# Will this change to a Trainium2 kernel pass its check?

The kernel runs 3 model parts in a row (starcoder3, gmlpb, pe) on the 8 cores of one Trainium2 chip. It is written with Tile and Bass and kept as a source tree under src/, which a build step joins into one file. The check builds it, runs it in the instruction-level simulator with the race detector on, and compares the outputs with a reference. The source before the change passes.

## The change

~~~diff
--- a/src/common/arena.py
+++ b/src/common/arena.py
@@ -7,7 +7,7 @@
     "turned": (2, 3),
     "mixed": 4,
     "beside": (5, 6, 7),
-    "first_norm": (0, 1, 2, 3),
+    "first_norm": (0, 1, 2, 3, 4),
     "queries": (0, 1, 2, 3, 4, 5),
     "rotation": (6, 7),
     "turn_a": (1, 2, 3),
--- a/src/common/attention.py
+++ b/src/common/attention.py
@@ -8,6 +8,7 @@
     def __init__(self, k, scores, weights, turned, banks, small):
         self.k, self.scores, self.weights, self.turned, self.banks, self.small = k, scores, weights, turned, banks, small
         self.count, self.out_credit, self.last = 0, {}, {}
+        self.outs = set()
     def begin(self, tile):
         k, width, keys = self.k, 128 * tile.n, tile.keys()
         scores = k.bank(self.scores.take(k.PE))[:, 0:width]
@@ -47,6 +48,7 @@
     def product(self, tile):
         k, pT = self.k, self.pT(tile)
         k.PE.wait(tile.ready, self.out_credit.get(tile.bank))
+        self.outs.add(tile.bank)
         for j in range(tile.n):
             last = k.pe.matmul(tile.out(), tile.value(j), pT[:, j, :], start=j == 0, stop=j == tile.n - 1)
         tile.done = k.PE.mark(last)
--- a/src/common/flip.py
+++ b/src/common/flip.py
@@ -13,10 +13,10 @@
     if on_act:
         return k.ACT.mark(k.act.activation(out, in_, ACT.Identity, bias=bias, scale=gain))
     return k.DVE.mark(k.dve.tensor_scalar(out, in_, gain, bias, OP.mult, OP.add))
-def turn_rows(k, own, n, blocks, ready, gain, bias, banks, on_act=False):
-    rows, bank = n.shape[0], banks.take(k.PE)
+def turn_rows(k, own, block, blocks, ready, gain, bias, banks, on_act=False):
+    rows, bank = own.shape[-1], banks.take(k.PE)
     k.PE.wait(ready)
-    view, turned = flip(k, bank, [n[:, b, :] for b in blocks], k.mem["ident"][:], rows)
+    view, turned = flip(k, bank, [block(b) for b in blocks], k.mem["ident"][:], rows)
     (k.ACT if on_act else k.DVE).wait(turned)
     for i, b in enumerate(blocks):
         point = affine_copy(k, on_act, own[:, i, :], view[:, i, :], gain(b), bias(b))
--- a/src/common/norm_rows.py
+++ b/src/common/norm_rows.py
@@ -1,11 +1,13 @@
 from src.common.kern import OP
 EPS = 1e-5
-def row_stats(k, x, stats, mv, ready=None, eps=EPS):
-    dve, (rows, width) = k.DVE, x.shape
-    n = width // 512
-    for i in range(n):
+def row_stats(k, pieces, stats, mv, ready=None, eps=EPS):
+    dve, n = k.DVE, len(pieces)
+    for i, piece in enumerate(pieces):
+        x = piece()
+        rows = x.shape[0]
         dve.wait(ready[i] if ready else None)
-        dve.mark(k.dve.bn_stats(stats[:rows, i, :], x[:, 512 * i : 512 * i + 512]))
+        last = k.dve.bn_stats(stats[:rows, i, :], x)
+    dve.mark(last)
     dve.wait_own()
     dve.mark(k.dve.bn_aggr(mv[:rows, :], stats[:rows, 0:n, :]))
     dve.wait_own()
@@ -14,14 +16,8 @@
     rows, cols = variance.shape
     k.POOL.wait(k.DVE.mark(k.dve.tensor_scalar(variance, variance, eps, None, OP.add)))
     return k.POOL.mark(k.pool.tensor_tensor(variance, variance, k.mem["minus_half"][:rows, :cols], OP.pow))
-def center_scale(k, out, x, mv, ready, pieces=1):
+def center_scale(k, out, x, mv, ready=None):
     k.DVE.wait(ready)
-    rows, width = x.shape
-    n = width // pieces
-    points = []
-    for i in range(pieces):
-        cols = slice(n * i, n * i + n)
-        args = mv[:rows, 0:1], mv[:rows, 1:2], OP.subtract, OP.mult
-        points.append(k.DVE.mark(k.dve.tensor_scalar(out[:, cols], x[:, cols], *args)))
-    return points
+    rows = x.shape[0]
+    return k.DVE.mark(k.dve.tensor_scalar(out, x, mv[:rows, 0:1], mv[:rows, 1:2], OP.subtract, OP.mult))
 
--- a/src/common/rows.py
+++ b/src/common/rows.py
@@ -1,10 +1,7 @@
 from concourse import bass
 P, OWN = 128, 16
-def own_rows(k, out, dram, tiles):
-    pairs = []
-    for n, t in enumerate(tiles):
-        pairs.append((out[OWN * n : OWN * n + OWN, :], dram[bass.ds(k.pid * OWN + P * t, OWN), :]))
-    return pairs
+def own_rows(k, dram, cols):
+    return dram.rearrange("(t q) f -> t q f", q=P)[:, bass.ds(k.pid * OWN, OWN), cols]
 def natural(by_core, first, n):
     cols = by_core[:, :, OWN * first : OWN * (first + n)]
     return cols.rearrange("q c (t p) -> q t c p", p=OWN)
--- a/src/common/setup.py
+++ b/src/common/setup.py
@@ -12,7 +12,8 @@
         at(f"vec{page}", [128, 128], F32, offset + 512 * page, ("start", "end"))
     at("small", [128, 64], F32, offset + 1024, ("start", "end"))
     at("minus_half", [128, 8], F32, offset + 1280, ("start", "end"))
-    return offset + 1312
+    at("scratch", [128, 8], F32, offset + 1312, ("start", "end"))
+    return offset + 1344
 def matrices(k):
     m = k.mem
     with section(k, "identity"):
@@ -37,6 +38,9 @@
         cols = k.vec.columns(name)
         point = k.ACT.mark(k.act.mul(cols, cols, factor))
     k.over(point, bank, f"vec{page}")
+def table(k, function):
+    with section(k, f"table_{function}"):
+        k.ACT.mark(k.act.activation(k.mem["scratch"][:, 0:1], k.mem["minus_half"][:, 0:1], function))
 def warm(k, n, name, bank=7):
     with section(k, f"warm_{name}"):
         for i in range(n):
--- a/src/common/weave.py
+++ b/src/common/weave.py
@@ -29,7 +29,6 @@
             next(it)
         att.over()
         banks.over(k)
-        for bank, point in att.out_credit.items():
-            k.over(point, bank)
-        k.over([(line, line.count, k.section_id) for line in (k.PE, k.ACT) if line.count], mix)
+        ends = [(line, line.count, k.section_id) for line in (k.PE, k.ACT) if line.count]
+        k.over(ends, mix, *(bank for bank in att.outs if bank in k.touched))
 
--- a/src/gmlpb/rows.py
+++ b/src/gmlpb/rows.py
@@ -7,15 +7,15 @@
 def stats(k, b, x):
     with section(k, f"gm_rowstats{b}"):
         small = k.mem["small"]
-        row_stats(k, x(), small[0:ROWS, 0:6].rearrange("p (n s) -> p n s", s=6), small[0:ROWS, 48:50])
+        row_stats(k, [x], small[0:ROWS, 0:6].rearrange("p (n s) -> p n s", s=6), small[0:ROWS, 48:50])
 def turn(k, b, x):
     m = k.mem
     with section(k, f"gm_turn{b}"):
         turns = Ring([0])
-        (ready,) = center_scale(k, m["gm_rows_n"][:], x(), m["small"][0:ROWS, 48:50], None)
+        ready = center_scale(k, m["gm_rows_n"][:], x(), m["small"][0:ROWS, 48:50])
         gain, bias = (lambda i: k.vec(f"gm_g_a{b}", i)), (lambda i: k.vec(f"gm_b_a{b}", i))
-        n = m["gm_rows_n"][:].rearrange("r (k p) -> r k p", p=128)
-        k.over(turn_rows(k, m["gm_h_own"], n, range(KT), ready, gain, bias, turns), "gm_h_own")
+        block = lambda i: m["gm_rows_n"][:, 128 * i : 128 * i + 128]
+        k.over(turn_rows(k, m["gm_h_own"], block, range(KT), ready, gain, bias, turns), "gm_h_own")
         turns.over(k)
 def add_bias(k, b, x):
     with section(k, f"gm_bias{b}"):
--- a/src/pe/enter.py
+++ b/src/pe/enter.py
@@ -6,17 +6,17 @@
     with section(k, "pe_stats"):
         small = k.mem["small"]
         stats_ = small[:, 0:6].rearrange("p (n s) -> p n s", s=6)
-        row_stats(k, k.mem["gm_y"][0:ROWS, :], stats_, small[:, 48:50])
+        row_stats(k, [lambda: k.mem["gm_y"][0:ROWS, :]], stats_, small[:, 48:50])
 def norm(k):
     m = k.mem
     with section(k, "pe_in"):
-        (ready,) = center_scale(k, m["pe_n"][:], m["gm_y"][0:ROWS, :], m["small"][:, 48:50], None)
+        ready = center_scale(k, m["pe_n"][:], m["gm_y"][0:ROWS, :], m["small"][:, 48:50])
         points, gain, bias = [], (lambda i: k.vec("pe_g_a", i)), (lambda i: k.vec("pe_b_a", i))
-        n, banks = m["pe_n"][:].rearrange("r (k p) -> r k p", p=P), Ring([0, 1])
+        block, banks = (lambda i: m["pe_n"][:, P * i : P * i + P]), Ring([0, 1])
         for half in range(2):
             own = m["pe_h_own"][:, 4 * half : 4 * half + 4, :]
             shifted = [(lambda i, f=f: f(4 * half + i)) for f in (gain, bias)]
-            points.append(turn_rows(k, own, n, range(4), ready, *shifted, banks, on_act=half == 1))
+            points.append(turn_rows(k, own, block, range(4), ready, *shifted, banks, on_act=half == 1))
         banks.over(k)
         k.over(points, "pe_h_own")
 def tables(k):
--- a/src/pe/layer.py
+++ b/src/pe/layer.py
@@ -1,15 +1,17 @@
 from src.common.exchange import meeting
+from src.common.kern import ACT
 from src.common.order import Ring, section
 from src.common.parts import Parts
 from src.common.root import LastOutput, Output
+from src.common.setup import table
 from src.gmlpb import rows
 from src.pe import attend, enter, loads, mlp, owned, qkv
 from src.pe.config import COLS, TILES
 def early_loads(k):
     k.stream.send([loads.tables(k), loads.w_qkv(k), loads.weights(k, "o")])
 def late_loads(k):
+    k.stream.send([loads.repeated(k, "pe_scales", ("ls_a", "ls_m")), loads.repeated(k, "pe_bias", ("b_o", "b_down"))])
     k.stream.send([loads.weights(k, "up"), loads.weights(k, "down")])
-    k.stream.send([loads.repeated(k, "pe_scales", ("ls_a", "ls_m")), loads.repeated(k, "pe_bias", ("b_o", "b_down"))])
 def send_parts(k, meet):
     for t in range(TILES):
         meet.scatter_rows(k.mem[f"pe_recv{t}"][:], k.mem[f"pe_part{t}"][:])
@@ -30,6 +32,7 @@
     k.rest.fill("pe_h")
     late_loads(k)
     qkv.run(k)
+    table(k, ACT.Exp)
     k.rest.fill("pe_qkv")
     recv = [m[f"pe_recv{t}"][:] for t in range(TILES)]
     high = [k.rest.output(range(2)), k.rest.output(range(2, 5))]
@@ -46,6 +49,7 @@
             owned.norm(k, ready, turns)
             sums.over(k)
             turns.over(k)
+        table(k, ACT.Gelu_apprx_tanh)
         meet.gather_turned(m["pe_h2"][:], m["pe_h2_own"])
         owned.base(k, 1, lambda cols: m["pe_x4"][:, cols])
         k.rest.fill("pe_h2")
--- a/src/pe/owned.py
+++ b/src/pe/owned.py
@@ -26,13 +26,15 @@
 def norm(k, ready, turns):
     m, small = k.mem, k.mem["small"]
     mv, last = small[:, 50:52], {}
-    rstd = row_stats(k, m["pe_x4"][:], small[:, 12:24].rearrange("p (n s) -> p n s", s=6), mv, ready)
-    scaled = center_scale(k, m["pe_n2"][:], m["pe_x4"][:], mv, rstd, pieces=2)
+    half = [lambda name, i=i: m[name][:, 512 * i : 512 * i + 512] for i in range(2)]
+    pieces = [lambda i=i: half[i]("pe_x4") for i in range(2)]
+    rstd = row_stats(k, pieces, small[:, 12:24].rearrange("p (n s) -> p n s", s=6), mv, ready)
+    scaled = [center_scale(k, half[i]("pe_n2"), half[i]("pe_x4"), mv, rstd) for i in range(2)]
     gain, bias = (lambda b: k.vec("pe_g_m", b)), (lambda b: k.vec("pe_b_m", b))
     for g in range(2):
         own, blocks = m["pe_h2_own"][:, 4 * g : 4 * g + 4, :], range(4 * g, 4 * g + 4)
-        n = m["pe_n2"][:].rearrange("r (k p) -> r k p", p=128)
-        point = turn_rows(k, own, n, blocks, scaled[g], gain, bias, turns, on_act=g == 1)
+        block = lambda b: m["pe_n2"][:, 128 * b : 128 * b + 128]
+        point = turn_rows(k, own, block, blocks, scaled[g], gain, bias, turns, on_act=g == 1)
         last[point[0]] = point
     k.over(list(last.values()), "pe_h2_own")
     assert KT == 8
--- a/src/starcoder3/config.py
+++ b/src/starcoder3/config.py
@@ -5,7 +5,10 @@
 KT = WIDTH // P
 TILES, WINDOW_TILES = 5, 4
 UP_BLOCKS = HIDDEN // CORES // P
-GROUPS = (5, 5, 7, 7)
+PIECE = 6
+PIECES = KT // PIECE
+GROUPS = (5, 5, 5, 5, 4)
+LAST = len(GROUPS) - 1
 HALF = KT // 2
 COLS = WIDTH // 512
 ROWS = 16 * TILES
@@ -18,6 +21,10 @@
         self.at = slice(first, first + n)
 A, B = Chunk("A", 0, 2), Chunk("B", 2, 3)
 CHUNKS = (A, B)
+def piece(rows, g):
+    return rows[:, P * PIECE * g : P * PIECE * (g + 1)]
+def block(rows, b):
+    return piece(rows, b // PIECE).rearrange("r (p j) -> r j p", j=PIECE)[:, b % PIECE, :]
 def group_of(groups):
     return [(g, i) for g, n in enumerate(groups) for i in range(n)]
 
--- a/src/starcoder3/layer.py
+++ b/src/starcoder3/layer.py
@@ -2,7 +2,8 @@
 from src.common.exchange import meeting
 from src.common.order import Ring, section
 from src.common.parts import Parts
-from src.common.setup import warm
+from src.common.kern import ACT
+from src.common.setup import table, warm
 from src.gmlpb import layer as gm_layer
 from src.gmlpb import loads as gm_loads
 from src.gmlpb import positions as gm_positions
@@ -10,9 +11,9 @@
 from src.gmlpb.config import OWN as GM_OWN
 from src.pe import loads as pe_loads
 from src.starcoder3 import attend, down, kv, ln1, loads, q, residual, up
-from src.starcoder3.config import A, B, COLS, TILES, UP_BLOCKS
+from src.starcoder3.config import A, B, COLS, LAST, TILES, UP_BLOCKS
 def first_loads(k):
-    k.stream.send([loads.rows(k)])
+    k.stream.send(loads.rows(k))
     k.side_stream.send([loads.affine(k), loads.vectors(k), loads.rotation(k), loads.bias_kv(k)])
     k.stream.send([load for g in range(4) for load in loads.w_kv(k, g)])
     k.stream.send([loads.w_q(k, g) for g in range(4)], max_dma_last_dim=768)
@@ -22,8 +23,9 @@
     k.stream.send([(name, dmas)] + gm_loads.biases(k))
 def queries(k):
     m = k.mem
-    with meeting(k, [m[f"sc_h{g}"][:] for g in range(4)] + [m["sc_k_raw"][:], m["sc_v"][:]]) as meet:
-        warm(k, 34, "start")
+    with meeting(k, [m[f"sc_h{g}"][:] for g in range(LAST + 1)] + [m["sc_k_raw"][:], m["sc_v"][:]]) as meet:
+        table(k, ACT.Exp)
+        warm(k, 28, "start")
         ln1.affine(k)
         ln1.run(k)
         ln1.send(k, meet)
@@ -31,7 +33,7 @@
         kv.send(k, meet)
         ln1.vectors(k)
         ln1.tables(k)
-    k.stream.hold(["sc_h3"])
+    k.stream.hold([f"sc_h{LAST}"])
     k.stream.send(loads.residual(k))
     k.stream.send([loads.w_o(k, h) for h in range(3)] + [loads.w_up(k, g) for g in range(4)])
     other_vectors(k)
@@ -80,6 +82,7 @@
     for b in range(2):
         gm_positions.permute(k, b)
 def sum_b(k):
+    table(k, ACT.Gelu_apprx_tanh)
     with section(k, "sc_sumB"):
         sums = Ring(BANKS["sums_b"])
         for j in range(COLS):
--- a/src/starcoder3/ln1.py
+++ b/src/starcoder3/ln1.py
@@ -1,33 +1,41 @@
 from src.common.arena import BANKS
-from src.common.flip import turn_rows
+from src.common.flip import flip, turn_rows
 from src.common.norm_rows import center_scale, row_stats
 from src.common.order import Ring, section
 from src.common.setup import turn_vectors
-from src.starcoder3.config import GROUPS, KT, P, SCALE, TILES, TOKENS
+from src.starcoder3.config import GROUPS, P, PIECE, PIECES, SCALE, TILES, TOKENS, block, piece
 def run(k):
     m = k.mem
     with section(k, "sc_stats"):
         small = m["small"]
         stats, mv = small[:, 0:36].rearrange("p (n s) -> p n s", s=6), small[:, 48:50]
-        row_stats(k, m["sc_x"][:], stats, mv)
+        row_stats(k, [lambda i=i: m[f"sc_x_{i // 3}"][:, 512 * (i % 3) : 512 * (i % 3) + 512] for i in range(6)], stats, mv)
     with section(k, "sc_ln1"):
-        n, banks, first = m["sc_n"], Ring(BANKS["first_norm"]), 0
-        scaled = center_scale(k, n[:], m["sc_x"][:], m["small"][:, 48:50], None, pieces=2)
+        n, banks, first, scaled = m["sc_n"], Ring(BANKS["first_norm"]), 0, []
+        gain, bias = (lambda b: k.affine("g_a", b)), (lambda b: k.affine("b_a", b))
         for g, blocks in enumerate(GROUPS):
-            gain, bias = (lambda b: k.affine("g_a", b)), (lambda b: k.affine("b_a", b))
-            own, view = m[f"sc_h_own{g}"], n[:].rearrange("r (p k) -> r k p", k=KT)
-            point = turn_rows(k, own, view, range(first, first + blocks), scaled, gain, bias, banks, on_act=g in (1, 3))
+            tiles = range(first, first + blocks)
+            while len(scaled) < min(PIECES, -(-tiles.stop // PIECE) + (g == 0)):
+                i = len(scaled)
+                x = piece(m[f"sc_x_{i // 2}"][:], i % 2)
+                scaled.append(center_scale(k, piece(n[:], i), x, m["small"][:, 48:50]))
+            own, ready = m[f"sc_h_own{g}"], scaled[(tiles.stop - 1) // PIECE]
+            point = turn_rows(k, own, lambda b: block(n[:], b), tiles, ready, gain, bias, banks, on_act=g in (1, 3))
             k.over(point, f"sc_h_own{g}")
             first += blocks
         banks.over(k)
 def affine(k):
     with section(k, "sc_affine"):
-        k.POOL.mark(k.pool.tensor_copy(k.mem["sc_affine"][:], k.mem["sc_affine_raw"][:]))
+        raw = k.mem["sc_affine_raw"][:].rearrange("r (p j) -> r j p", j=PIECE)
+        view, turned = flip(k, 5, [raw[:, j, :] for j in range(PIECE)], k.mem["ident"][:], 4 * PIECES)
+        out = k.mem["sc_affine"][:].rearrange("p i (g j) -> p i g j", j=PIECE)
+        k.ACT.wait(turned)
+        k.ACT.mark(k.act.copy(out, view.rearrange("p j (i g) -> p i g j", g=PIECES)))
 def vectors(k):
     with section(k, "sc_vectors"):
         turn_vectors(k, 0, 4, scaled=[("sc_b_q", SCALE)])
 def send(k, meet):
-    for g in range(4):
+    for g in range(len(GROUPS)):
         meet.gather_turned(k.mem[f"sc_h{g}"][:], k.mem[f"sc_h_own{g}"])
 def tables(k):
     m = k.mem
--- a/src/starcoder3/loads.py
+++ b/src/starcoder3/loads.py
@@ -1,18 +1,20 @@
 from src.common.rows import own_rows
-from src.starcoder3.config import A, B, P, TILES
-def tiles(dram):
-    return dram.rearrange("(p k) f -> p k f", p=P)
+from src.starcoder3.config import A, B, P, PIECE, PIECES, TILES, WIDTH
+def piece(dram, g):
+    return dram[P * PIECE * g : P * PIECE * (g + 1), :].rearrange("(p j) f -> p j f", p=P)
 def whole(k, name, source):
     return name, [(k.mem[name][:], source)]
 def rows(k):
-    return "sc_x", own_rows(k, k.mem["sc_x"], k.ins["starcoder3_x"], range(TILES))
+    half, x = WIDTH // 2, k.ins["starcoder3_x"]
+    return [(f"sc_x_{i}", [(k.mem[f"sc_x_{i}"][:], own_rows(k, x, slice(half * i, half * i + half)))]) for i in range(2)]
 def vectors(k):
     names = ("b_q", "b_up")
     return k.vec.loads(0, [("sc_" + name, "starcoder3_" + name) for name in names])
 def affine(k):
     out, pairs = k.mem["sc_affine_raw"], []
     for i, name in enumerate(("g_a", "b_a", "g_m", "b_m")):
-        pairs.append((out[:, i, :], k.ins["starcoder3_" + name].rearrange("(p k) -> p k", p=P)))
+        row = k.ins["starcoder3_" + name].rearrange("(g c) -> g c", g=PIECES)
+        pairs.append((out[PIECES * i : PIECES * (i + 1), :], row))
     return "sc_affine_raw", pairs
 def rotation(k):
     out = k.mem["sc_rot_raw"]
@@ -21,19 +23,20 @@
     out = k.mem["sc_bias_kv"]
     return "sc_bias_kv", [(out[:, 256 * i : 256 * i + 256], k.ins["starcoder3_" + n][:].unsqueeze(0)) for i, n in enumerate(("b_k", "b_v"))]
 def w_kv(k, g):
-    return [whole(k, f"sc_w{n}{g}", tiles(k.ins["starcoder3_w_" + n])[:, 6 * g : 6 * g + 6, :]) for n in "kv"]
+    return [whole(k, f"sc_w{n}{g}", piece(k.ins["starcoder3_w_" + n], g)) for n in "kv"]
 def w_q(k, g):
-    return whole(k, f"sc_wq{g}", tiles(k.ins["starcoder3_w_q"])[:, 6 * g : 6 * g + 6, :])
+    return whole(k, f"sc_wq{g}", piece(k.ins["starcoder3_w_q"], g))
 def w_up(k, g):
-    return whole(k, f"sc_wup{g}", tiles(k.ins["starcoder3_w_up"])[:, 6 * g : 6 * g + 6, :])
+    return whole(k, f"sc_wup{g}", piece(k.ins["starcoder3_w_up"], g))
 def w_o(k, h):
     return whole(k, f"sc_wo{h}", k.ins["starcoder3_w_o"][P * h : P * h + P, :])
 def w_down(k, b):
     return whole(k, f"sc_wdown{b}", k.ins["starcoder3_w_down"][P * b : P * b + P, :])
 def residual(k):
-    x, out = k.mem["sc_x"], []
+    out, half = [], WIDTH // 2
     for c in (A, B):
-        name, rows_ = f"sc_x1{c.name}", x[16 * c.first : 16 * c.first + c.rows, :]
-        out.append((name, [(k.mem[name][:], rows_)], "sc_x"))
+        name, rows_ = f"sc_x1{c.name}", slice(16 * c.first, 16 * c.first + c.rows)
+        pairs = [(k.mem[name][:, half * i : half * i + half], k.mem[f"sc_x_{i}"][rows_, :]) for i in range(2)]
+        out.append((name, pairs, "sc_x_0", "sc_x_1"))
     return out
 
--- a/src/starcoder3/plan.py
+++ b/src/starcoder3/plan.py
@@ -1,5 +1,5 @@
 from src.common.kern import BF16, F32
-from src.starcoder3.config import A, B, CHUNKS, COLS, GROUPS, HALF, HEADS, KT, ROWS, TILES, TOKENS, UP_BLOCKS, WIDTH
+from src.starcoder3.config import A, B, CHUNKS, COLS, GROUPS, HALF, HEADS, KT, P, PIECE, PIECES, ROWS, TILES, TOKENS, UP_BLOCKS, WIDTH
 SLOT = 6144
 RA, RB, RC, RD, RE, RF, S = 0, 31232, 61952, 92672, 129536, 147968, 166400
 def place(k, s):
@@ -31,7 +31,7 @@
         at(f"sc_high_recv{t}", [128, 512 * (COLS - 1)], BF16, RD + 5120 * t, ("gm_0", "end"))
     at("sc_affine", [128, 4, KT], F32, places["end"] + 2560, ("start", "sc_upA"))
     at("vec_rows1", [128, 128], BF16, places["end"] + 2944, ("start", "sc_upA"))
-    at("sc_affine_raw", [128, 4, KT], BF16, RC + 4 * SLOT + 1280, ("start", "sc_ln1"))
+    at("sc_affine_raw", [4 * PIECES, P * PIECE], BF16, RC + 4 * SLOT + 1280, ("start", "sc_ln1"))
     at("sc_y0", [ROWS, 512], BF16, places["end"], ("gm_0", "end"))
     return places
 def weights(at):
@@ -39,20 +39,21 @@
         at(f"sc_wk{g}", [128, 6, 256], BF16, RB + SLOT * g, ("start", "sc_kv"))
         at(f"sc_wv{g}", [128, 6, 256], BF16, RB + SLOT * g + 3072, ("start", "sc_kv"))
         at(f"sc_wq{g}", [128, 6, 384], BF16, RE + 4608 * g, ("start", "sc_q"))
-        at(f"sc_wup{g}", [128, 6, 768], BF16, RD + 9216 * g, ("start", "sc_upB"))
+        at(f"sc_wup{g}", [128, 6, 768], BF16, RD + 9216 * g, ("sc_att" if g == 3 else "start", "sc_upB"))
     for h in range(HEADS):
         at(f"sc_wo{h}", [128, WIDTH], BF16, RF + SLOT * h, ("start", "sc_collectA"))
     for b in range(UP_BLOCKS):
         base, first = (RE, "sc_att") if b < 3 else (RF, "sc_upA")
         at(f"sc_wdown{b}", [128, WIDTH], BF16, base + SLOT * (b % 3), (first, "gm_1"))
 def first_norm(at):
-    at("sc_x", [ROWS, WIDTH], BF16, RC, ("start", "sc_ln1"))
+    at("sc_x_0", [ROWS, WIDTH // 2], BF16, RC, ("start", "sc_ln1"))
+    at("sc_x_1", [ROWS, WIDTH // 2], BF16, RB + 4 * SLOT, ("start", "sc_ln1"))
     at("sc_n", [ROWS, WIDTH], BF16, RC + SLOT, ("start", "sc_ln1"))
-    own, all_ = RC + 2 * SLOT, RA
+    own, slots = RC + 2 * SLOT, (RA, RA + 6400, RA + 12800, RA + 22016, RD + 27648)
     for g, n in enumerate(GROUPS):
         at(f"sc_h_own{g}", [128, n, ROWS], BF16, own, ("start", "sc_kv"))
-        at(f"sc_h{g}", [128, 8, n, ROWS], BF16, all_ + 256 * (g == 3), ("start", "sc_q"))
-        own, all_ = own + 160 * n, all_ + 1280 * n
+        at(f"sc_h{g}", [128, 8, n, ROWS], BF16, slots[g], ("start", "sc_q"))
+        own += 160 * n
     at("sc_k_rows", [ROWS, 256], BF16, RC + 2 * SLOT + 3840, ("start", "sc_kv"))
     at("sc_k_dup", [128, 8, ROWS], BF16, RC + 2 * SLOT + 4352, ("start", "sc_kv"))
     at("sc_v_dup", [ROWS, 8, 128], BF16, RC + 3 * SLOT, ("start", "sc_kv"))
--- a/src/starcoder3/q.py
+++ b/src/starcoder3/q.py
@@ -2,7 +2,7 @@
 from src.common.order import Ring, section
 from src.common.rope import Rotation
 from src.common.rows import by_tile, natural
-from src.starcoder3.config import CHUNKS, GROUPS, HEADS, KT, P, SCALE
+from src.starcoder3.config import CHUNKS, GROUPS, HEADS, KT, LAST, P, SCALE
 def group(k, pair, g):
     m, (head, c, bank) = k.mem, pair
     out, first = by_tile(k.bank(bank)[:, 0 : c.size]), sum(GROUPS[:g])
@@ -16,7 +16,7 @@
     m = k.mem
     with section(k, "sc_q"):
         pairs = [(head, c, BANKS["queries"][2 * head + i]) for head in range(HEADS) for i, c in enumerate(CHUNKS)]
-        for g in range(3):
+        for g in range(LAST):
             for pair in pairs:
                 group(k, pair, g)
         raws, banks = Ring([f"sc_raw{i}" for i in range(3)]), Ring(BANKS["rotation"])
@@ -28,7 +28,7 @@
         for pair in pairs + [None]:
             if pair:
                 head, c, bank = pair
-                ready, psum = group(k, pair, 3), k.bank(bank)[:, 0 : c.size]
+                ready, psum = group(k, pair, LAST), k.bank(bank)[:, 0 : c.size]
             if begun:
                 (h, b), (raw, at, point) = begun
                 raws.at = at
--- a/src/starcoder3/residual.py
+++ b/src/starcoder3/residual.py
@@ -3,7 +3,7 @@
 from src.common.kern import OP
 from src.common.norm_rows import center_scale, inverse_root
 from src.common.order import Ring, section
-from src.starcoder3.config import HALF, KT, WIDTH
+from src.starcoder3.config import HALF, PIECE, WIDTH, block, piece
 def add_bias(k, chunk, name):
     x1, row = k.mem[f"sc_x1{chunk.name}"], k.ins["starcoder3_" + name][:].unsqueeze(0)
     k.pool.dma_start(out=x1[:], in_=row.to_broadcast([chunk.rows, WIDTH]), accum_op=OP.add, max_dma_last_dim=3072)
@@ -21,22 +21,21 @@
         k.DVE.mark(k.dve.bn_aggr(mv[:rows, :], k.mem["small"][:rows, 16:52].rearrange("p (n s) -> p n s", s=6)))
         k.DVE.wait_own()
         inverse_root(k, mv[:rows, 1:2])
-def scale(k, chunk):
+def scale(k, chunk, half):
     x1, n, mv = k.mem[f"sc_x1{chunk.name}"], k.mem[f"sc_n2{chunk.name}"], k.mem["small"][:, 52:54]
-    return center_scale(k, n[:], x1[:], mv, None, pieces=3)
+    return [center_scale(k, piece(n[:], g), piece(x1[:], g), mv) for g in (2 * half, 2 * half + 1)]
 def turn(k, chunk, half, ready, banks):
     own, n, points = k.mem[f"sc_h2{chunk.name}_own{half}"], k.mem[f"sc_n2{chunk.name}"], []
     gain, bias = (lambda b: k.affine("g_m", b)), (lambda b: k.affine("b_m", b))
     for i in range(2):
-        blocks = range(HALF * half + 6 * i, HALF * half + 6 * i + 6)
-        piece, view = own[:, 6 * i : 6 * i + 6, :], n[:].rearrange("r (p k) -> r k p", k=KT)
-        points.append(turn_rows(k, piece, view, blocks, ready, gain, bias, banks, i == 1))
+        blocks, out = range(HALF * half + PIECE * i, HALF * half + PIECE * (i + 1)), own[:, PIECE * i : PIECE * (i + 1), :]
+        points.append(turn_rows(k, out, lambda b: block(n[:], b), blocks, ready[i], gain, bias, banks, on_act=i == 0))
     k.over(points, f"sc_h2{chunk.name}_own{half}")
 def turn_and_send(k, chunk, meet, free, pieces=lambda half: None):
     name, banks = chunk.name, Ring(free)
     for half in range(2):
         with section(k, f"sc_turn{name}{half}"):
-            scaled = scale(k, chunk) if half == 0 else None
+            scaled = scale(k, chunk, half)
             pieces(half)
             turn(k, chunk, half, scaled, banks)
             banks.over(k)
~~~

## Review

The change alters offsets in src/starcoder3/plan.py, whose full text is not yet printed. The question here is which byte ranges and lifetimes its lines give to every tile in the regions RA to RF before the change, so that the new offsets can be compared with them.

~~~text
$ cat -n src/starcoder3/plan.py | sed -n '1,80p'
1	from src.common.kern import BF16, F32
2	from src.starcoder3.config import A, B, CHUNKS, COLS, GROUPS, HALF, HEADS, KT, ROWS, TILES, TOKENS, UP_BLOCKS, WIDTH
3	SLOT = 6144
4	RA, RB, RC, RD, RE, RF, S = 0, 31232, 61952, 92672, 129536, 147968, 166400
5	def place(k, s):
6	    at = k.mem.place
7	    weights(at)
8	    first_norm(at)
9	    for i, c in enumerate(CHUNKS):
10	        at(f"sc_x1{c.name}", [c.rows, WIDTH], BF16, s + 6144 * i, ("start", "end"))
11	    s += 12288
12	    at("sc_bias_kv", [1, 512], BF16, s, ("start", "sc_kv"))
13	    places = {"bias0": s, "att": s + 4096, "mix": s + 16640, "h2own": s + 20480, "end": s + 24320}
14	    attention(at, places)
15	    for h in range(2):
16	        at(f"sc_h2A_own{h}", [128, HALF, A.rows], BF16, places["bias0"] + 2048 + 768 * h, ("sc_collectA", "sc_upA"))
17	        own = places["end"] + 3200 if h else places["h2own"] + 2560
18	        at(f"sc_h2B_own{h}", [128, HALF, B.rows], BF16, own, ("sc_collectA", "sc_upA"))
19	        at(f"sc_h2A{h}", [128, 8, HALF, A.rows], BF16, RA + 6400 * h, ("sc_collectA", "sc_upA"))
20	        at(f"sc_h2B{h}", [128, 8, HALF, B.rows], BF16, RA + 12800 + 9216 * h, ("sc_collectA", "sc_upB"))
21	    at("sc_hidA", [128, UP_BLOCKS, 256], BF16, places["att"], ("sc_upA", "gm_1"))
22	    at("sc_hidB", [128, UP_BLOCKS, 384], BF16, places["att"] + 3072, ("sc_upA", "pe_in"))
23	    at("sc_n2A", [A.rows, WIDTH], BF16, RB, ("sc_collectA", "sc_collectA"))
24	    at("sc_n2B", [48, WIDTH], BF16, RB + SLOT, ("sc_collectA", "sc_upA"))
25	    for t in range(TILES):
26	        at(f"sc_part{t}", [128, WIDTH], BF16, RB + SLOT * t, ("sc_att", "sc_att" if t < 2 else "sc_collectA"))
27	        at(f"sc_recv{t}", [128, WIDTH], BF16, RC + SLOT * t, ("sc_att", "sc_collectA"))
28	        at(f"sc_low_part{t}", [128, 512], BF16, RB + SLOT * t, ("sc_upB", "gm_0"))
29	        at(f"sc_low_recv{t}", [128, 512], BF16, RC + SLOT * t, ("sc_upA", "gm_0"))
30	        at(f"sc_high_part{t}", [128, 512 * (COLS - 1)], BF16, RB + SLOT * t + 1024, ("gm_0", "pe_in"))
31	        at(f"sc_high_recv{t}", [128, 512 * (COLS - 1)], BF16, RD + 5120 * t, ("gm_0", "end"))
32	    at("sc_affine", [128, 4, KT], F32, places["end"] + 2560, ("start", "sc_upA"))
33	    at("vec_rows1", [128, 128], BF16, places["end"] + 2944, ("start", "sc_upA"))
34	    at("sc_affine_raw", [128, 4, KT], BF16, RC + 4 * SLOT + 1280, ("start", "sc_ln1"))
35	    at("sc_y0", [ROWS, 512], BF16, places["end"], ("gm_0", "end"))
36	    return places
37	def weights(at):
38	    for g in range(4):
39	        at(f"sc_wk{g}", [128, 6, 256], BF16, RB + SLOT * g, ("start", "sc_kv"))
40	        at(f"sc_wv{g}", [128, 6, 256], BF16, RB + SLOT * g + 3072, ("start", "sc_kv"))
41	        at(f"sc_wq{g}", [128, 6, 384], BF16, RE + 4608 * g, ("start", "sc_q"))
42	        at(f"sc_wup{g}", [128, 6, 768], BF16, RD + 9216 * g, ("start", "sc_upB"))
43	    for h in range(HEADS):
44	        at(f"sc_wo{h}", [128, WIDTH], BF16, RF + SLOT * h, ("start", "sc_collectA"))
45	    for b in range(UP_BLOCKS):
46	        base, first = (RE, "sc_att") if b < 3 else (RF, "sc_upA")
47	        at(f"sc_wdown{b}", [128, WIDTH], BF16, base + SLOT * (b % 3), (first, "gm_1"))
48	def first_norm(at):
49	    at("sc_x", [ROWS, WIDTH], BF16, RC, ("start", "sc_ln1"))
50	    at("sc_n", [ROWS, WIDTH], BF16, RC + SLOT, ("start", "sc_ln1"))
51	    own, all_ = RC + 2 * SLOT, RA
52	    for g, n in enumerate(GROUPS):
53	        at(f"sc_h_own{g}", [128, n, ROWS], BF16, own, ("start", "sc_kv"))
54	        at(f"sc_h{g}", [128, 8, n, ROWS], BF16, all_ + 256 * (g == 3), ("start", "sc_q"))
55	        own, all_ = own + 160 * n, all_ + 1280 * n
56	    at("sc_k_rows", [ROWS, 256], BF16, RC + 2 * SLOT + 3840, ("start", "sc_kv"))
57	    at("sc_k_dup", [128, 8, ROWS], BF16, RC + 2 * SLOT + 4352, ("start", "sc_kv"))
58	    at("sc_v_dup", [ROWS, 8, 128], BF16, RC + 3 * SLOT, ("start", "sc_kv"))
59	    at("sc_rot_raw", [128, 2, TILES, 64], BF16, RC + 3 * SLOT + 2048, ("start", "sc_ln1"))
60	    at("vec_rows0", [128, 128], BF16, RC + 3 * SLOT + 4608, ("start", "sc_q"))
61	    at("sc_k_raw", [128, 8, ROWS], BF16, RC + 4 * SLOT, ("start", "sc_q"))
62	def attention(at, places):
63	    s = places["att"]
64	    at("sc_q", [128, HEADS, TOKENS], BF16, s, ("sc_q", "sc_att"))
65	    at("sc_kT", [128, TOKENS], BF16, s + 3840, ("sc_q", "sc_att"))
66	    at("sc_v", [128, TILES, 128], BF16, s + 5120, ("sc_kv", "sc_att"))
67	    for i in range(3):
68	        at(f"sc_p{i}", [128, 512], BF16, s + 6400 + 1024 * i, ("sc_att", "sc_att"))
69	        at(f"sc_pT{i}", [128, 512], BF16, s + 9472 + 1024 * i, ("sc_att", "sc_att"))
70	        at(f"sc_raw{i}", [128, 384], BF16, s + 6400 + 768 * i, ("sc_q", "sc_q"))
71	    for i in range(4):
72	        at(f"sc_turn{i}", [128, 384], BF16, s + 8704 + 768 * i, ("sc_q", "sc_q"))
73	    at("sc_mix", [128, HEADS, TOKENS], BF16, places["mix"], ("sc_att", "sc_collectA"))
74	    at("sc_cos", [128, TOKENS], BF16, places["h2own"], ("start", "sc_q"))
75	    at("sc_sin", [128, TOKENS], BF16, places["h2own"] + 1280, ("start", "sc_q"))
~~~

The listing gave the answer: plan.py line 42 puts sc_wup3 at RD plus 27648, the offset the change gives to the fifth sc_h group. The question here is which files src/ holds, so that the engine, section and stream classes can be found.

~~~text
$ wc -l src/*
    1 src/NAME
  206 src/build.py
   42 src/common/arena.py
   59 src/common/attention.py
   10 src/common/collect.py
   28 src/common/consts.py
   40 src/common/exchange.py
   24 src/common/flip.py
   36 src/common/kern.py
   26 src/common/norm_rows.py
   47 src/common/order.py
   24 src/common/parts.py
   23 src/common/root.py
   25 src/common/rope.py
   12 src/common/rows.py
   45 src/common/setup.py
   11 src/common/softmax.py
   22 src/common/stream.py
   29 src/common/vectors.py
   34 src/common/weave.py
    6 src/gmlpb/config.py
   78 src/gmlpb/features.py
   53 src/gmlpb/layer.py
   38 src/gmlpb/loads.py
   44 src/gmlpb/plan.py
   39 src/gmlpb/positions.py
   28 src/gmlpb/rows.py
    7 src/main.py
   44 src/pe/attend.py
    8 src/pe/config.py
   35 src/pe/enter.py
   68 src/pe/layer.py
   18 src/pe/loads.py
   24 src/pe/mlp.py
   38 src/pe/owned.py
   42 src/pe/plan.py
   38 src/pe/qkv.py
   28 src/schedule.py
   19 src/shards.py
    3 src/stages.py
   50 src/starcoder3/attend.py
   22 src/starcoder3/config.py
   32 src/starcoder3/down.py
   32 src/starcoder3/kv.py
  109 src/starcoder3/layer.py
   43 src/starcoder3/ln1.py
   38 src/starcoder3/loads.py
   75 src/starcoder3/plan.py
   41 src/starcoder3/q.py
   43 src/starcoder3/residual.py
   53 src/starcoder3/rest.py
   23 src/starcoder3/up.py
 1963 total
~~~

The file list showed src/common/stream.py with 22 lines. The question here is how stream.send and hold order a load against earlier tiles, and whether two extra names in one entry are accepted.

~~~text
$ cat -n src/common/stream.py | sed -n '1,22p'
1	class Stream:
2	    def __init__(self, k, name, engine, depth):
3	        self.k, self.name, self.engine, self.turn = k, name, engine, 0
4	        self.held = k.tc.alloc_semaphore(f"{name}_held")
5	        self.ring = [k.tc.alloc_semaphore(f"{name}{i}") for i in range(depth)]
6	    def hold(self, names):
7	        done = {}
8	        with self.k.tc.tile_critical(name=f"{self.name}_hold{self.turn}", done=done):
9	            tensors = [self.k.mem[x][:] for x in names]
10	            self.engine.keepalive_nop([self.engine.lower_ap(x) for x in tensors])
11	            self.engine.nop().then_inc(self.held, 1)
12	            done[(self.held, 1)] = tensors
13	    def send(self, loads, **how):
14	        assert len(loads) <= len(self.ring)
15	        done = {}
16	        with self.k.tc.tile_critical(name=f"{self.name}_{self.turn}", done=done):
17	            for name, dmas, *sources in loads:
18	                sem = self.ring[self.turn % len(self.ring)]
19	                self.turn += 1
20	                for out, in_ in dmas:
21	                    self.engine.dma_start(out=out, in_=in_, **how).then_inc(sem, 16)
22	                done[(sem, 16 * len(dmas))] = [self.k.mem[x][:] for x in (name, *sources)]
~~~

The file list showed src/common/arena.py with 42 lines, which the change edits at first_norm. The question here is how place and item access open and close a tile's lifetime.

~~~text
$ cat -n src/common/arena.py | sed -n '1,42p'
1	import math
2	from concourse import mybir
3	from src.stages import WHEN
4	SLAB = 207 * 1024
5	BANKS = {
6	    "scores": (0, 1),
7	    "turned": (2, 3),
8	    "mixed": 4,
9	    "beside": (5, 6, 7),
10	    "first_norm": (0, 1, 2, 3),
11	    "queries": (0, 1, 2, 3, 4, 5),
12	    "rotation": (6, 7),
13	    "turn_a": (1, 2, 3),
14	    "hidden": (0, 1, 2, 3, 4, 5),
15	    "sums_b": (6, 7),
16	    "turn_b": (0, 1, 6, 7),
17	    "low": (4, 5, 6),
18	    "rest": (6, 7),
19	}
20	class Placed:
21	    def __init__(self, name, handle, touch):
22	        self.name, self.handle, self.touch, self.shape = name, handle, touch, handle.shape
23	    def __getitem__(self, key):
24	        self.touch(self.name, self.handle)
25	        return self.handle[key]
26	class Arena:
27	    def __init__(self, nc, touch):
28	        self.nc, self.touch = nc, touch
29	        self.base = -(-nc.sbuf_base // 32) * 32
30	        nc.alloc_sbuf_tensor("arena", [128, SLAB], mybir.dt.uint8)
31	        self.placed, self.tensors = [], {}
32	    def place(self, name, shape, dtype, offset, life):
33	        size, life = math.prod(shape[1:]) * mybir.dt.size(dtype), (WHEN[life[0]], WHEN[life[1]])
34	        assert offset % 32 == 0 and offset + size <= SLAB, (name, offset, size)
35	        for other, at, length, lives in self.placed:
36	            apart = at + length <= offset or offset + size <= at or lives[1] < life[0] or life[1] < lives[0]
37	            assert apart, f"{name} {offset, size, life} meets {other} {at, length, lives}"
38	        self.placed.append((name, offset, size, life))
39	        handle = self.nc.alloc_sbuf_tensor_at(name, list(shape), dtype, offset=self.base + offset)
40	        self.tensors[name] = Placed(name, handle, self.touch)
41	    def __getitem__(self, name):
42	        return self.tensors[name]
~~~

arena.py lines 32 to 37 compare declared lifetimes through the table WHEN of src/stages.py and look at no real access. The file list showed src/starcoder3/layer.py with 109 lines. The question here is in which order the loads, the meeting, kv, q, attention, residual and bias additions are called.

~~~text
$ cat -n src/starcoder3/layer.py | sed -n '1,80p'
1	from src.common.arena import BANKS
2	from src.common.exchange import meeting
3	from src.common.order import Ring, section
4	from src.common.parts import Parts
5	from src.common.setup import warm
6	from src.gmlpb import layer as gm_layer
7	from src.gmlpb import loads as gm_loads
8	from src.gmlpb import positions as gm_positions
9	from src.gmlpb.config import BLOCKS as GM_BLOCKS
10	from src.gmlpb.config import OWN as GM_OWN
11	from src.pe import loads as pe_loads
12	from src.starcoder3 import attend, down, kv, ln1, loads, q, residual, up
13	from src.starcoder3.config import A, B, COLS, TILES, UP_BLOCKS
14	def first_loads(k):
15	    k.stream.send([loads.rows(k)])
16	    k.side_stream.send([loads.affine(k), loads.vectors(k), loads.rotation(k), loads.bias_kv(k)])
17	    k.stream.send([load for g in range(4) for load in loads.w_kv(k, g)])
18	    k.stream.send([loads.w_q(k, g) for g in range(4)], max_dma_last_dim=768)
19	def other_vectors(k):
20	    name, dmas = k.vec.loads(1, gm_loads.vectors(k) + pe_loads.vectors(k))
21	    dmas += k.vec.own_loads(1, gm_loads.own_vectors(k), GM_BLOCKS, GM_OWN)
22	    k.stream.send([(name, dmas)] + gm_loads.biases(k))
23	def queries(k):
24	    m = k.mem
25	    with meeting(k, [m[f"sc_h{g}"][:] for g in range(4)] + [m["sc_k_raw"][:], m["sc_v"][:]]) as meet:
26	        warm(k, 34, "start")
27	        ln1.affine(k)
28	        ln1.run(k)
29	        ln1.send(k, meet)
30	        kv.run(k)
31	        kv.send(k, meet)
32	        ln1.vectors(k)
33	        ln1.tables(k)
34	    k.stream.hold(["sc_h3"])
35	    k.stream.send(loads.residual(k))
36	    k.stream.send([loads.w_o(k, h) for h in range(3)] + [loads.w_up(k, g) for g in range(4)])
37	    other_vectors(k)
38	    for c in (A, B):
39	        residual.add_bias(k, c, "b_o")
40	    q.run(k)
41	def attention(k):
42	    m, woven = k.mem, attend.Woven(k)
43	    outs = [m[f"sc_recv{t}"][:] for t in range(TILES)] + [m[f"sc_h2{c.name}{half}"][:] for c in (A, B) for half in range(2)]
44	    with meeting(k, outs) as meet:
45	        woven.run("sc_att0", 11)
46	        attend.send(k, meet, [0, 1])
47	        def sum_piece(mixed, j):
48	            residual.collect_piece(k, A, j, woven.banks)
49	        woven.run("sc_att1", 2)
50	        woven.extra = [lambda mixed, j=j: sum_piece(mixed, j) for j in range(COLS)]
51	        woven.parts.evacuate_by(("act",))
52	        woven.run("sc_att2", 1)
53	        attend.send(k, meet, [2])
54	        k.stream.hold(["sc_recv2"])
55	        k.stream.send([loads.w_down(k, b) for b in range(3)])
56	        woven.run("sc_att3", 2)
57	        residual.norm(k, A)
58	        woven.run("sc_att4", 1)
59	        parts = Parts(k, Ring(BANKS["rest"]), ("act",))
60	        def last_pieces(half):
61	            attend.project(k, parts, TILES - 1, half)
62	            parts.banks.over(k)
63	        residual.turn_and_send(k, A, meet, BANKS["turn_a"], last_pieces)
64	        with section(k, "sc_att5"):
65	            for j in range(2, COLS):
66	                attend.project(k, parts, TILES - 1, j)
67	            parts.banks.over(k)
68	        attend.send(k, meet, range(3, TILES))
69	        residual.add_bias(k, A, "b_down")
70	        gm_layer.vectors(k)
71	        up.blocks(k, A, 0)
72	        sum_b(k)
73	        up.blocks(k, A, 1, range(3))
74	        residual.turn_and_send(k, B, meet, BANKS["turn_b"])
75	        up.blocks(k, A, 1, range(3, UP_BLOCKS))
76	        residual.add_bias(k, B, "b_down")
77	    k.stream.hold(["sc_recv4"])
78	    k.stream.send([loads.w_down(k, b) for b in range(3, UP_BLOCKS)])
79	    gm_layer.weights(k)
80	    for b in range(2):
~~~

In src/starcoder3/residual.py the change moves half of center_scale into the second turn section. The question here is who calls scale, turn and add_bias in that file, and what lies between the two halves.

~~~text
$ cat -n src/starcoder3/residual.py | sed -n '1,43p'
1	from src.common.collect import add_parts
2	from src.common.flip import turn_rows
3	from src.common.kern import OP
4	from src.common.norm_rows import center_scale, inverse_root
5	from src.common.order import Ring, section
6	from src.starcoder3.config import HALF, KT, WIDTH
7	def add_bias(k, chunk, name):
8	    x1, row = k.mem[f"sc_x1{chunk.name}"], k.ins["starcoder3_" + name][:].unsqueeze(0)
9	    k.pool.dma_start(out=x1[:], in_=row.to_broadcast([chunk.rows, WIDTH]), accum_op=OP.add, max_dma_last_dim=3072)
10	def collect_piece(k, chunk, j, banks):
11	    m, rows, cols, bank = k.mem, chunk.rows, slice(512 * j, 512 * j + 512), banks.take(k.PE)
12	    x1, stats = m[f"sc_x1{chunk.name}"], m["small"][0:rows, 16 + 6 * j : 22 + 6 * j]
13	    psum, summed = add_parts(k, bank, [m[f"sc_recv{t}"][:, cols] for t in chunk.tiles], rows, [])
14	    k.DVE.wait(summed)
15	    banks.free(k.DVE.mark(k.dve.tensor_tensor(x1[:, cols], psum, x1[:, cols], OP.add)))
16	    k.DVE.wait_own()
17	    k.DVE.mark(k.dve.bn_stats(stats, x1[:, cols]))
18	def norm(k, chunk):
19	    rows, mv = chunk.rows, k.mem["small"][:, 52:54]
20	    with section(k, f"sc_norm{chunk.name}"):
21	        k.DVE.mark(k.dve.bn_aggr(mv[:rows, :], k.mem["small"][:rows, 16:52].rearrange("p (n s) -> p n s", s=6)))
22	        k.DVE.wait_own()
23	        inverse_root(k, mv[:rows, 1:2])
24	def scale(k, chunk):
25	    x1, n, mv = k.mem[f"sc_x1{chunk.name}"], k.mem[f"sc_n2{chunk.name}"], k.mem["small"][:, 52:54]
26	    return center_scale(k, n[:], x1[:], mv, None, pieces=3)
27	def turn(k, chunk, half, ready, banks):
28	    own, n, points = k.mem[f"sc_h2{chunk.name}_own{half}"], k.mem[f"sc_n2{chunk.name}"], []
29	    gain, bias = (lambda b: k.affine("g_m", b)), (lambda b: k.affine("b_m", b))
30	    for i in range(2):
31	        blocks = range(HALF * half + 6 * i, HALF * half + 6 * i + 6)
32	        piece, view = own[:, 6 * i : 6 * i + 6, :], n[:].rearrange("r (p k) -> r k p", k=KT)
33	        points.append(turn_rows(k, piece, view, blocks, ready, gain, bias, banks, i == 1))
34	    k.over(points, f"sc_h2{chunk.name}_own{half}")
35	def turn_and_send(k, chunk, meet, free, pieces=lambda half: None):
36	    name, banks = chunk.name, Ring(free)
37	    for half in range(2):
38	        with section(k, f"sc_turn{name}{half}"):
39	            scaled = scale(k, chunk) if half == 0 else None
40	            pieces(half)
41	            turn(k, chunk, half, scaled, banks)
42	            banks.over(k)
43	        meet.gather_turned(k.mem[f"sc_h2{name}{half}"][:], k.mem[f"sc_h2{name}_own{half}"])
~~~

stream.py accepts extra source names, and layer.py answered the order: lines 34 to 40 send w_up before q.run, while the new sc_h4 and sc_wup3 both start at RD plus 27648. Under the change the second half of turn_and_send also reads x1, through scale, in program order before add_bias of the same chunk at lines 69 and 76. The question here is what q.run reads.

~~~text
$ cat -n src/starcoder3/q.py | sed -n '1,41p'
1	from src.common.arena import BANKS
2	from src.common.order import Ring, section
3	from src.common.rope import Rotation
4	from src.common.rows import by_tile, natural
5	from src.starcoder3.config import CHUNKS, GROUPS, HEADS, KT, P, SCALE
6	def group(k, pair, g):
7	    m, (head, c, bank) = k.mem, pair
8	    out, first = by_tile(k.bank(bank)[:, 0 : c.size]), sum(GROUPS[:g])
9	    for i in range(GROUPS[g]):
10	        kt = first + i
11	        w = m[f"sc_wq{kt // 6}"][:, kt % 6, P * head : P * head + P]
12	        moving = natural(m[f"sc_h{g}"][:, :, i, :], c.first, c.n)
13	        product = k.pe.matmul(out, w, moving, start=kt == 0, stop=kt == KT - 1)
14	    return k.PE.mark(product)
15	def run(k):
16	    m = k.mem
17	    with section(k, "sc_q"):
18	        pairs = [(head, c, BANKS["queries"][2 * head + i]) for head in range(HEADS) for i, c in enumerate(CHUNKS)]
19	        for g in range(3):
20	            for pair in pairs:
21	                group(k, pair, g)
22	        raws, banks = Ring([f"sc_raw{i}" for i in range(3)]), Ring(BANKS["rotation"])
23	        rotation = Rotation(k, "half_turn", raws, [f"sc_turn{i}" for i in range(4)], banks)
24	        for c in CHUNKS:
25	            raw, cols = natural(m["sc_k_raw"][:], c.first, c.n), c.cols
26	            rotation.finish(m["sc_kT"][:, cols], raw, None, m["sc_cos"][:, cols], m["sc_sin"][:, cols], by_tile)
27	        begun = None
28	        for pair in pairs + [None]:
29	            if pair:
30	                head, c, bank = pair
31	                ready, psum = group(k, pair, 3), k.bank(bank)[:, 0 : c.size]
32	            if begun:
33	                (h, b), (raw, at, point) = begun
34	                raws.at = at
35	                out = m["sc_q"][:, h, b.cols]
36	                rotation.finish(out, raw, point, m["sc_cos"][:, b.cols], m["sc_sin"][:, b.cols])
37	            if pair:
38	                raw, point = rotation.start(psum, ready, k.vec("sc_b_q", head), SCALE)
39	                begun = (head, c), (raw, raws.at, point)
40	                k.over(point, bank)
41	        banks.over(k)
~~~

q.py line 12 reads sc_h4 after the send. The collision of sc_wup3 with sc_h4 depends on whether anything reorders the sends of starcoder3/layer.py against q.run. The question here is what src/schedule.py does with the order of the sections and sends.

~~~text
$ cat -n src/schedule.py | sed -n '1,28p'
1	from src.common import setup
2	from src.common.stream import Stream
3	from src.common.vectors import Vectors
4	from src.gmlpb import layer as gm_layer
5	from src.gmlpb import plan as gm_plan
6	from src.pe import layer as pe_layer
7	from src.pe import plan as pe_plan
8	from src.starcoder3 import layer, plan
9	from src.starcoder3.rest import Rest
10	def run(k):
11	    places = plan.place(k, setup.place(k, plan.S))
12	    gm_plan.place(k, places)
13	    pe_plan.place(k, places)
14	    k.vec = Vectors(k)
15	    k.stream, k.side_stream = Stream(k, "sp", k.sp, 12), Stream(k, "act", k.act, 5)
16	    with k.tc.manual_schedule():
17	        program(k)
18	GAPS = {"upA": 0, "low": 3, "gm_norm": 1, "gm_h": 3, "gm_stats": 2, "gm_parts": 2}
19	GAPS |= {"pe_norm": 1, "pe_h": 5, "pe_qkv": 2, "pe_parts": 1, "pe_h2": 4}
20	def program(k):
21	    k.rest = Rest(k, GAPS)
22	    setup.matrices(k)
23	    layer.first_loads(k)
24	    layer.queries(k)
25	    layer.attention(k)
26	    layer.mlp(k)
27	    low = gm_layer.run(k)
28	    pe_layer.run(k, [low])
~~~

schedule.py runs program under manual_schedule. The printed lines so far show no check of the arena against real accesses. The question here is which files of lib/concourse name such a check.

~~~text
$ grep -rnE 'def tile_critical|def alloc_sbuf_tensor_at|class .*(Overlap|Uninit|Stale|BadRead)|uninitialized|overwritten|unwritten' lib/concourse
(library or docs, not printed)
~~~

The same hazard needs the rule for two tensors placed on the same bytes. The question here is which pages of docs/ describe overlapping tensors, manual_schedule and a read of bytes that another tensor has taken.

~~~text
$ grep -rnE 'overlap|alloc_sbuf_tensor_at|another tensor|manual_schedule' docs
(library or docs, not printed)
~~~

The earlier grep of lib/concourse pointed to lib/concourse/bass_interp_rust.pyi lines 453 to 465 for the option check_uninitialized_reads. The question here is what that check counts as a bad read when a second tensor has been written over the first one's bytes.

~~~text
$ cat -n lib/concourse/bass_interp_rust.pyi | sed -n '440,480p'
(library or docs, not printed)
~~~

The grep of docs/ pointed to lines 154 to 194 of the Tile page for aliases; the simulator stub says that with check_uninitialized_reads on, its default, a read of bytes whose last writer was another tensor raises. The question here is how Tile orders aliases around section bodies.

~~~text
$ cat -n docs/trainium-docs/programming-models/02-tile.md | sed -n '144,196p'
(library or docs, not printed)
~~~

The page read settles the order of aliases outside a section's body and at its edges. Whether 80 rows against 5 by 16 are accepted stays open, as does the single mark of bn_stats. The collision of sc_h4 and sc_wup3 is settled by lines read. What does the check report on the changed kernel?

## Verdict

1. The change splits sc_h into five groups and puts sc_h4 at RD+27648, 8*4*80*2=5120 bytes. sc_wup3 lies at RD+9216*3, the same offset (plan.py line 42). Before, sc_h stayed in RA.
2. The new life "sc_att" of sc_wup3 satisfies arena.py lines 35 to 37, which compare declared stages, not accesses.
3. layer.py line 36 still sends w_up for g=3 before q.run at line 40, and the hold at line 34 waits for the gather of sc_h4, not its readers. Under schedule.py line 16 each engine keeps the written order of its instructions. Tile orders the aliases: gather, load of sc_wup3, then q.
4. q.py line 12 then reads sc_h4 from bytes last written through sc_wup3. With check_uninitialized_reads on, its default, the simulator raises when a matmul such as this one reads bytes whose last writer was another tensor.
5. Bias hazard closed: turn_and_send (residual.py lines 37 to 43) finishes both halves before add_bias at layer.py lines 69 and 76.
6. Open: whether the DMA accepts 80 rows against 5 by 16, and whether one mark after six bn_stats suffices. Both are weighed as likely harmless. The overwritten sc_h4 weighs most: bad read.

Forecast: bad read.

## The check

~~~text
tile_stack_starcoder3_gmlpb_pe.py: 50 modules, 1833 lines
E   concourse.bass_interp.WorkerFailure: Worker process crashed during simulation: 2 (exit code 1), 3 (exit code 1), 4 (exit code 1), 5 (exit code 1), 6 (exit code 1), 7 (exit code 1), 8 (exit code 1)
E   Worker 2 raised RuntimeError: Attempt to read data for sbuf tensor timed_kernel/sc_h4_146 (id: 57) accessed memory that's potentially conflicting with
E     - timed_kernel/sc_wup3_124 (debug: Some(OpDebugInfo(OpDebugInfoData { op_name: None, tensorizer_id: None, filename: Some("tile_stack_starcoder3_gmlpb_pe.py"), lineno: Some(46), bass_funcname: Some("common_arena__Arena.place"), kernel_name: Some("test_tile_stack_starcoder3_gmlpb_pe:timed_kernel"), 
E    [len(self.mem_ids) = 233]
E   caused by RuntimeError: in instruction I-889: OpDebugInfo(OpDebugInfoData { op_name: None, tensorizer_id: None, filename: Some("tile_stack_starcoder3_gmlpb_pe.py"), lineno: Some(1568), bass_funcname: Some("starcoder3_q__group"), kernel_name: Some("test_tile_stack_starcoder3_gmlpb_pe:timed_kernel"), 
E   (The other workers' errors are in this exception's `raised`, and on stderr.)
1 failed
~~~

## Finding the cause

The check named sc_h4 read by group of q.py over bytes of sc_wup3, so the order in queries is at fault. The question here is how the lines of queries in src/starcoder3/layer.py now read, so that the load of the fourth piece can be moved behind q.run.

~~~text
$ cat -n src/starcoder3/layer.py | sed -n '14,62p'
14	from src.starcoder3.config import A, B, COLS, LAST, TILES, UP_BLOCKS
15	def first_loads(k):
16	    k.stream.send(loads.rows(k))
17	    k.side_stream.send([loads.affine(k), loads.vectors(k), loads.rotation(k), loads.bias_kv(k)])
18	    k.stream.send([load for g in range(4) for load in loads.w_kv(k, g)])
19	    k.stream.send([loads.w_q(k, g) for g in range(4)], max_dma_last_dim=768)
20	def other_vectors(k):
21	    name, dmas = k.vec.loads(1, gm_loads.vectors(k) + pe_loads.vectors(k))
22	    dmas += k.vec.own_loads(1, gm_loads.own_vectors(k), GM_BLOCKS, GM_OWN)
23	    k.stream.send([(name, dmas)] + gm_loads.biases(k))
24	def queries(k):
25	    m = k.mem
26	    with meeting(k, [m[f"sc_h{g}"][:] for g in range(LAST + 1)] + [m["sc_k_raw"][:], m["sc_v"][:]]) as meet:
27	        table(k, ACT.Exp)
28	        warm(k, 28, "start")
29	        ln1.affine(k)
30	        ln1.run(k)
31	        ln1.send(k, meet)
32	        kv.run(k)
33	        kv.send(k, meet)
34	        ln1.vectors(k)
35	        ln1.tables(k)
36	    k.stream.hold([f"sc_h{LAST}"])
37	    k.stream.send(loads.residual(k))
38	    k.stream.send([loads.w_o(k, h) for h in range(3)] + [loads.w_up(k, g) for g in range(4)])
39	    other_vectors(k)
40	    for c in (A, B):
41	        residual.add_bias(k, c, "b_o")
42	    q.run(k)
43	def attention(k):
44	    m, woven = k.mem, attend.Woven(k)
45	    outs = [m[f"sc_recv{t}"][:] for t in range(TILES)] + [m[f"sc_h2{c.name}{half}"][:] for c in (A, B) for half in range(2)]
46	    with meeting(k, outs) as meet:
47	        woven.run("sc_att0", 11)
48	        attend.send(k, meet, [0, 1])
49	        def sum_piece(mixed, j):
50	            residual.collect_piece(k, A, j, woven.banks)
51	        woven.run("sc_att1", 2)
52	        woven.extra = [lambda mixed, j=j: sum_piece(mixed, j) for j in range(COLS)]
53	        woven.parts.evacuate_by(("act",))
54	        woven.run("sc_att2", 1)
55	        attend.send(k, meet, [2])
56	        k.stream.hold(["sc_recv2"])
57	        k.stream.send([loads.w_down(k, b) for b in range(3)])
58	        woven.run("sc_att3", 2)
59	        residual.norm(k, A)
60	        woven.run("sc_att4", 1)
61	        parts = Parts(k, Ring(BANKS["rest"]), ("act",))
62	        def last_pieces(half):
~~~

The message settles that bytes of sc_h4 now belong to sc_wup3 when q reads them. The question here is which lines of src/ name sc_wup or w_up, so that each load and each read of the fourth piece is seen before its send is moved.

~~~text
$ grep -rnE 'sc_wup|w_up\b|q\.run\(' src
src/starcoder3/layer.py:38:    k.stream.send([loads.w_o(k, h) for h in range(3)] + [loads.w_up(k, g) for g in range(4)])
src/starcoder3/layer.py:42:    q.run(k)
src/starcoder3/plan.py:42:        at(f"sc_wup{g}", [128, 6, 768], BF16, RD + 9216 * g, ("sc_att" if g == 3 else "start", "sc_upB"))
src/starcoder3/up.py:11:        w = m[f"sc_wup{kt // 6}"][:, kt % 6, P * b : P * b + P]
src/starcoder3/loads.py:29:def w_up(k, g):
src/starcoder3/loads.py:30:    return whole(k, f"sc_wup{g}", piece(k.ins["starcoder3_w_up"], g))
src/shards.py:6:    "starcoder3_w_up": (None, ALL),
src/shards.py:16:    "pe_w_up": (None, ALL),
~~~

The listings answered both questions: src/starcoder3/layer.py line 38 is the one call of loads.w_up, ahead of q.run at line 42, and up.py line 11 is where sc_wup is read. Does the kernel pass once the fourth piece is sent behind q.run?

The message names sc_h4, read by group of starcoder3/q.py, over bytes that sc_wup3 has taken. The change placed sc_h4 at RD+27648 through slots in first_norm of src/starcoder3/plan.py, where line 42 puts sc_wup3 at RD+9216*3, the same offset, and moved the start of the declared life of sc_wup3 to sc_att, but not its load. In src/starcoder3/layer.py the gather fills sc_h4, line 36 holds the stream for it, line 38 loads all four w_up pieces, and q.run follows at line 42. Under the manual schedule and the alias rule the load of sc_wup3 precedes the matmuls that read sc_h4. The load belongs behind q.run, as the new life says; Tile then makes it wait for the reads of sc_h4 in section sc_q.

~~~diff
--- a/src/starcoder3/layer.py
+++ b/src/starcoder3/layer.py
@@ -35,11 +35,12 @@
         ln1.tables(k)
     k.stream.hold([f"sc_h{LAST}"])
     k.stream.send(loads.residual(k))
-    k.stream.send([loads.w_o(k, h) for h in range(3)] + [loads.w_up(k, g) for g in range(4)])
+    k.stream.send([loads.w_o(k, h) for h in range(3)] + [loads.w_up(k, g) for g in range(3)])
     other_vectors(k)
     for c in (A, B):
         residual.add_bias(k, c, "b_o")
     q.run(k)
+    k.stream.send([loads.w_up(k, 3)])
 def attention(k):
     m, woven = k.mem, attend.Woven(k)
     outs = [m[f"sc_recv{t}"][:] for t in range(TILES)] + [m[f"sc_h2{c.name}{half}"][:] for c in (A, B) for half in range(2)]
~~~

The kernel likely passes: sc_q reads sc_h4 before sc_wup3 overwrites it, and the load on the SP queue still stands ahead of the hold on sc_recv2 and long before up reads sc_wup3. The shape of the sc_x loads already built, so no refusal is expected there.

~~~text
tile_stack_starcoder3_gmlpb_pe.py: 50 modules, 1834 lines
Relative error of output 0 in the simulator: 5.286e-03
Relative error of output 1 in the simulator: 7.846e-03
Relative error of output 2 in the simulator: 8.315e-03
1 passed
~~~

The fix was run again with one part left out at a time (lines of the changed kernel):
- src/starcoder3/layer.py:38: needed; without it: E   concourse.bass_interp.WorkerFailure: Worker process crashed during simulation: 1 (exit code 1), 2 (exit code 1), 3 (exit code 1), 4 (exit code 1), 5 (exit code 1), 6 (exit code 1), 7 (exit code 1)
- src/starcoder3/layer.py:43: needed; without it: E   concourse.bass_interp.WorkerFailure: Worker process crashed during simulation: 1 (exit code 1), 2 (exit code 1), 3 (exit code 1), 4 (exit code 1), 5 (exit code 1), 6 (exit code 1), 7 (exit code 1)

## Why

The change placed sc_h4 at RD+27648 in src/starcoder3/plan.py, the offset of sc_wup3, and moved the declared life of sc_wup3 to begin at sc_att. The assertion in Arena.place compares byte ranges and declared stages, so it let the two tiles share bytes. In src/starcoder3/layer.py the load of sc_wup3 still stood ahead of q.run, so it took the bytes before group of q.py read sc_h4; the failing run named that read as potentially conflicting with sc_wup3. With the load sent behind q.run alone the kernel passed; leaving out either part failed again, though those shortened messages name no tile.

In these runs, loading sc_wup3 ahead of q.run held while the sc_h tiles lay on other bytes, failed once sc_h4 shared its bytes, and with shared bytes one load behind q.run passed.

Read before the verdict: src/starcoder3/plan.py:1-80, src/common/stream.py:1-22, src/common/arena.py:1-42, src/starcoder3/layer.py:1-80, src/starcoder3/residual.py:1-43, src/starcoder3/q.py:1-41, src/schedule.py:1-28, lib/concourse/bass_interp_rust.pyi:440-480, docs/trainium-docs/programming-models/02-tile.md:144-196.
